# Will this change to a Trainium2 kernel pass its check?

The kernel runs 3 model parts in a row (beit, qwen317, starcoder3) on the 8 cores of one Trainium2 chip. It is written with Tile and Bass and kept as a source tree under src/, which a build step joins into one file. The check builds it, runs it in the instruction-level simulator with the race detector on, and compares the outputs with a reference. The source before the change passes.

## The change

~~~diff
--- a/src/beit/mlp.py
+++ b/src/beit/mlp.py
@@ -60,7 +60,8 @@
     exchange.scatter(k, x, tiles_of(k, "bgot", tiles), tiles_of(k, "bpart", tiles))
 def leave(k, at, x_in, tiles):
     t, n, o = k.t, at.n, own(k, tiles)
-    k.nc.tensor.wait_ge(k.s.got[x_in], 16)
+    for x in x_in:
+        k.nc.tensor.wait_ge(k.s.got[x], 16)
     sums = fold(k, n, [tiles_of(k, "bgot", (m,))[:, 0, :] for m in tiles], 8)
     return residual.add(k, at._replace(n=n + 1), n, sums, "ls_m", o.start, o.stop, t.by[:, o, :])
 
--- a/src/qwen317/tokens.py
+++ b/src/qwen317/tokens.py
@@ -2,13 +2,12 @@
 from src.common.matmul import fold
 from src.common.types import OP
 from src.qwen317.plan import vec
-def arrive(k, at, m, x, y):
+def arrive(k, at, x, y):
     nc, s, t = k.nc, k.s, k.t
-    own = slice(16 * m, 16 * m + 16)
-    at = norm.rms_finish(k, at, y, None, 1024, 0, t.qzs[:, own, :])
+    at = norm.rms_finish(k, at, y, None, 1024, 0, t.qzs[:])
     nc.gpsimd.wait_ge(s.nd, at.dve)
-    exchange.gather(k, x, spread(t.qz[:])[:, m:m + 1], t.qzs[:, own, :].rearrange("p (m t) c -> p m (t c)", t=16))
-    nc.vector.tensor_copy(t.qx[:, own, :].rearrange("p t (h j) -> p t h j", h=2), y.unsqueeze(2).to_broadcast([128, 16, 2, 8])).then_inc(s.nd, 1)
+    exchange.gather(k, x, spread(t.qz[:]), t.qzs[:].rearrange("p (m t) c -> p m (t c)", t=16))
+    nc.vector.tensor_copy(t.qx[:].rearrange("p t (h j) -> p t h j", h=2), y.unsqueeze(2).to_broadcast([128, 32, 2, 8])).then_inc(s.nd, 1)
     return at._replace(dve=at.dve + 1)
 def enter_sum(k, at, m, x):
     nc, s, t, n = k.nc, k.s, k.t, at.n
--- a/src/schedule.py
+++ b/src/schedule.py
@@ -23,8 +23,8 @@
             begin(k)
             at = beit_front(k)
             at = beit_handover(k, at)
-            at, parts = qwen_attention(k, at)
-            at, y0 = qwen_mlp(k, at, parts)
+            at, attention_done, y0 = qwen_attention(k, at)
+            at = qwen_mlp(k, at, attention_done)
             star_mlp(k, at, y0)
             finish(k)
         for i in range(2):
@@ -35,7 +35,7 @@
 def finish(k):
     nc, s = k.nc, k.s
     for x in range(33):
-        if x != 4:
+        if x != 9:
             nc.gpsimd.wait_ge(s.sent[x], 16)
     for c in range(2):
         nc.gpsimd.wait_ge(s.credit_sent[c], 16)
@@ -63,8 +63,8 @@
     stream.issue(k, qwen.loads(k, 0))
     stream.issue(k, beit.mlp_loads(k))
     stream.issue(k, qwen.loads(k, 1))
-    stream.issue(k, qwen.loads(k, 2, (s.got[9], 16)))
-    stream.issue(k, qwen.loads(k, 3))
+    stream.issue(k, qwen.loads(k, 2, (s.got[3], 16)))
+    stream.issue(k, qwen.loads(k, 3, (s.got[8], 16)))
 def beit_front(k):
     nc, s, t = k.nc, k.s, k.t
     at, turned = b_qkv.run(k, At())
@@ -95,26 +95,35 @@
     warm(k, at.n, 3)
     nc.tensor.wait_ge(s.vec2, b_qkv.VEC2)
     at = b_mlp.enter_center(k, at, rest)
+    warm(k, at.n, 2)
     made.append(at.n)
     at = b_mlp.up(k, at, 3, 3)
+    at = b_mlp.enter_finish(k, at, 4, rest)
     b_mlp.activate(k, 0, made[0])
-    at = mlp_down(k, at, 3, 0, made[0], 0)
-    b_mlp.send(k, 5, (3,), (at.w - 1,))
-    at = b_mlp.enter_finish(k, at, 7, rest)
     made.append(at.n)
     at = b_mlp.up(k, at, 4, 3)
     b_mlp.activate(k, 1, made[1])
-    at = mlp_down(k, at, 4, 1, made[1], 1)
-    b_mlp.send(k, 6, (4,), (at.w - 1,))
+    for i, m in enumerate(last):
+        at = mlp_down(k, at, m, i, made[i], i)
+        b_mlp.send(k, 5 + i, (m,), (at.w - 1,))
     merge(k, w, 8, range(3, 8))
-    norm.table(k)
-    for m in range(2):
-        y = t.by[:, 48 + 16 * m:64 + 16 * m, :]
-        warm(k, at.n, 3)
-        at = b_mlp.leave(k, at, 5 + m, (3 + m,))
-        at = norm.rms_sum(k, at, y)
-        warm(k, at.n, 3)
-        at = q_tok.arrive(k, at, m, 8 + m, y)
+    for m in (0, 1):
+        made.append(at.n)
+        at = b_mlp.up(k, at, m, 4)
+        b_mlp.activate(k, 2 + m, made[2 + m])
+    y = t.by[:, 48:, :]
+    norm.table(k)
+    at = b_mlp.leave(k, at, (5, 6), last)
+    at = norm.rms_sum(k, at, y)
+    at = mlp_down(k, at, 0, 2, made[2], 2)
+    at = q_tok.arrive(k, at, 8, y)
+    made.append(at.n)
+    at = b_mlp.up(k, at, 2, 4)
+    b_mlp.activate(k, 4, made[4])
+    for i, m in ((3, 1), (4, 2)):
+        at = mlp_down(k, at, m, i, made[i], 2)
+    b_mlp.send(k, 12, rest, range(at.w - 3, at.w))
+    norm.table(k)
     return at
 def mlp_down(k, at, m, i, made, sent):
     n = at.n
@@ -122,7 +131,7 @@
     return b_mlp.down(k, at, m, i, n, sent)
 def qwen_attention(k, at):
     nc, s, t = k.nc, k.s, k.t
-    u, n0 = at.soft, []
+    u = at.soft
     at = q_qkv.product(k, at, 0, 8)
     at = q_qkv.rotate(k, at, 0)
     for m in range(2):
@@ -130,52 +139,33 @@
         at = q_qkv.turn(k, at, m)
         at = q_attn.score(k, at, m, n)
         if m == 0:
-            at = q_qkv.product(k, at, 1, 9)
+            at = q_qkv.product(k, at, 1, 8)
             at = q_qkv.rotate(k, at, 1)
             for eng in (nc.scalar, nc.vector):
                 for x in (5, 6):
                     eng.wait_ge(s.sent[x], 16)
         at = q_attn.mix(k, at, m, u + 2 * m)
         at = q_attn.project(k, at, m, at.n - 1, 10 + m)
-    attention_done, ups = (s.pw, 2 * at.w), []
+    done = (s.pw, 2 * at.w)
+    at = b_mlp.leave(k, at, (12,), (0, 1, 2))
+    by_done = (s.nd, at.dve)
     for m in range(2):
-        ups.append(at.n)
-        at = b_mlp.up(k, at, m, 7)
-    at = q_tok.enter_sum(k, at, 0, 10)
-    warm(k, at.n, 2)
-    at = q_tok.enter_finish(k, at, 0, 13)
-    b_mlp.activate(k, 2, ups[0])
-    b_mlp.activate(k, 3, ups[1])
-    ups.append(at.n)
-    at = b_mlp.up(k, at, 2, 7)
-    first = at.n
-    at = mlp_down(k, at, 0, 2, ups[0], 2)
-    b_mlp.activate(k, 4, ups[2], first)
-    at = q_tok.enter_sum(k, at, 1, 11)
-    at = mlp_down(k, at, 1, 3, ups[1], 2)
-    norm.table(k)
-    at = q_tok.enter_finish(k, at, 1, 14)
-    at = mlp_down(k, at, 2, 4, ups[2], 2)
-    b_mlp.send(k, 12, (0, 1, 2), range(at.w - 3, at.w))
-    return at, (attention_done, (s.pw, 2 * at.w))
-def publish(k, x, y, out, ends):
-    for n in ends:
-        k.nc.gpsimd.wait_ge(k.s.fn[n % 4], n // 4 + 1)
-    exchange.gather_rows(k, x, y[:, :].rearrange("(m r p) f -> m r p f", p=16, r=8), out)
-def qwen_mlp(k, at, parts):
-    nc, s, t = k.nc, k.s, k.t
-    attention_done, beit_done = parts
+        warm(k, at.n, 2)
+        at = q_tok.enter_sum(k, at, m, 10 + m)
+        warm(k, at.n, 2)
+        at = q_tok.enter_finish(k, at, m, 13 + m)
+    at = rows(k, at, t.by[:], t.brows[:], by_done, (by_act, by_act))
+    return at, done, (at.n - 2, at.n - 1)
+def qwen_mlp(k, at, attention_done):
+    nc, s, t = k.nc, k.s, k.t
     stream.issue(k, qwen.loads(k, 4, attention_done))
     stream.issue(k, star.loads(k, 0, ()))
-    stream.issue(k, star.loads(k, 1, (beit_done,)))
+    stream.issue(k, star.loads(k, 1, ()))
     w = at.w
     for i in range(2):
         for h in range(2):
             q_mlp.block(k, w + i, w, 0, i, h, 13)
     at = at._replace(w=w + 2)
-    at = b_mlp.leave(k, at, 12, (0, 1, 2))
-    at = rows(k, at, t.by[:], t.brows[:], (s.nd, at.dve), (by_dve, by_act))
-    y0 = (at.n - 2, at.n - 1)
     at = q_mlp.down(k, at, 0, w + 1, 10)
     q_attn.send(k, 15, 0, (at.w - 2, at.w - 1))
     w = at.w
@@ -195,7 +185,11 @@
     q_attn.send(k, 16, 1, (at.w - 2, at.w - 1))
     nc.gpsimd.wait_ge(s.pw, 2 * at.w)
     exchange.grant(k, 1)
-    return at, y0
+    return at
+def publish(k, x, y, out, ends):
+    for n in ends:
+        k.nc.gpsimd.wait_ge(k.s.fn[n % 4], n // 4 + 1)
+    exchange.gather_rows(k, x, y[:, :].rearrange("(m r p) f -> m r p f", p=16, r=8), out)
 def star_mlp(k, at, y0):
     nc, s, t = k.nc, k.s, k.t
     publish(k, 19, k.y[0], t.brows[:], y0)
~~~

## Review

The change reorders the BEIT MLP tail and the Qwen attention and changes the gates of weight loads in src/schedule.py. Which waits and stream loads stand in src/schedule.py before the change?

~~~text
$ cat -n src/schedule.py | sed -n '1,80p'
1	from types import SimpleNamespace
2	from src.beit import attention as b_attn, mlp as b_mlp, plan as beit, qkv as b_qkv, residual as b_res
3	from src.common import arena, consts, exchange, norm, sems, stream, vectors
4	from src.common.evac import by_act, by_dve
5	from src.common.gains import merge, scale
6	from src.common.rows import rows
7	from src.common.stream import landed
8	from src.common.types import At, BF, F32
9	from src.common.warm import warm
10	from src.qwen317 import attention as q_attn, mlp as q_mlp, plan as qwen, qkv as q_qkv, tables, tokens as q_tok
11	from src.starcoder3 import mlp as s_mlp, plan as star, tokens as s_tok
12	def run(tc, ins, outs):
13	    nc = tc.nc
14	    base = -(-nc.sbuf_base // 32) * 32
15	    with nc.sbuf_tensor("arena", [128, arena.SBUF // 2], BF), nc.psum_tensor("psum", [128, 4096], F32) as psum:
16	        t = arena.place(nc, base, consts.ROWS + beit.ROWS + qwen.ROWS + star.ROWS)
17	        k = SimpleNamespace(tc=tc, nc=nc, ins=ins, outs=outs, s=sems.take(tc), t=t, psum=psum, load={}, dmas=0)
18	        k.y = [nc.dram_tensor(f"y{i}", list(outs[i].shape), BF) for i in range(2)]
19	        done = {(k.s.end, 4): [v[:] for n, v in vars(t).items() if n[:4] != "sout"] + [psum[:, :]]}
20	        done |= {(k.s.got[19 + i], 16): [k.y[i][:, :]] for i in range(2)}
21	        done |= {(k.s.got[27 + i], 16): [getattr(t, f"sout{i}")[:]] for i in range(6)}
22	        with tc.tile_critical(name="layers", done=done):
23	            begin(k)
24	            at = beit_front(k)
25	            at = beit_handover(k, at)
26	            at, parts = qwen_attention(k, at)
27	            at, y0 = qwen_mlp(k, at, parts)
28	            star_mlp(k, at, y0)
29	            finish(k)
30	        for i in range(2):
31	            nc.sync.dma_start(outs[i][:, :], k.y[i][:, :])
32	        for m in range(2):
33	            for i in range(3):
34	                nc.sync.dma_start(outs[2][128 * m:128 * m + 128, 1024 * i:1024 * i + 1024], getattr(t, f"sout{3 * m + i}")[:])
35	def finish(k):
36	    nc, s = k.nc, k.s
37	    for x in range(33):
38	        if x != 4:
39	            nc.gpsimd.wait_ge(s.sent[x], 16)
40	    for c in range(2):
41	        nc.gpsimd.wait_ge(s.credit_sent[c], 16)
42	    for eng in (nc.tensor, nc.scalar, nc.vector, nc.gpsimd):
43	        eng.drain().then_inc(s.end, 1)
44	def begin(k):
45	    nc, s, t = k.nc, k.s, k.t
46	    stream.issue(k, beit.loads(k, 0))
47	    vectors.load(k, nc.scalar, s.vec, t.bvec, [f"beit_{n}" for n in beit.VECTORS[:2]])
48	    for i, n in enumerate("qkv"):
49	        nc.scalar.dma_start(t.bbias[:, i * 128:i * 128 + 128], k.ins[f"beit_b_{n}"][:].unsqueeze(0)).then_inc(s.vec, 16)
50	    norm.table(k)
51	    consts.build(k)
52	    nc.tensor.wait_ge(s.cp, 2)
53	    nc.tensor.wait_ge(s.cd, 6)
54	    warm(k, 0, 20)
55	    vectors.load(k, nc.gpsimd, s.vec2, t.bvec[:, 16:], [f"beit_{n}" for n in beit.VECTORS[2:]])
56	    nc.gpsimd.dma_start(t.brow[:], k.ins["beit_b_up"][:].unsqueeze(0)).then_inc(s.vec2, 16)
57	    vectors.load(k, nc.gpsimd, s.vec2, t.qvec, qwen.VECTORS)
58	    qwen.small(k, nc.gpsimd)
59	    for row, n in ((t.srow, "up"), (t.sbias, "down")):
60	        nc.gpsimd.dma_start(row[:], k.ins[f"starcoder3_b_{n}"][:].unsqueeze(0)).then_inc(s.vec2, 16)
61	    k.pid = nc.sync.partition_id()
62	    stream.issue(k, beit.loads(k, 1))
63	    stream.issue(k, qwen.loads(k, 0))
64	    stream.issue(k, beit.mlp_loads(k))
65	    stream.issue(k, qwen.loads(k, 1))
66	    stream.issue(k, qwen.loads(k, 2, (s.got[9], 16)))
67	    stream.issue(k, qwen.loads(k, 3))
68	def beit_front(k):
69	    nc, s, t = k.nc, k.s, k.t
70	    at, turned = b_qkv.run(k, At())
71	    b_qkv.vectors(k)
72	    tables.vectors(k)
73	    at = b_res.start(k, at)
74	    nc.gpsimd.wait_ge(s.pn, at.n)
75	    exchange.grant(k, 0)
76	    nc.gpsimd.wait_ge(s.credit[0], 16)
77	    b_attn.ready(k, turned)
78	    return b_attn.run(k, at, (3, 4, 0, 1, 2), {3: (0, (3,)), 4: (1, (4,)), 2: (2, (0, 1, 2))}, {})
79	def beit_handover(k, at):
80	    nc, s, t = k.nc, k.s, k.t
~~~

The lines showed that finish waits on sent for exchanges 0 to 32 except 4, and that the Qwen loads of group 2 wait on got[9] while group 3 names no wait. How do beit_handover and qwen_attention run before the change, and which exchange numbers do they use?

~~~text
$ cat -n src/schedule.py | sed -n '79,158p'
79	def beit_handover(k, at):
80	    nc, s, t = k.nc, k.s, k.t
81	    last, rest, made, w, g = (3, 4), (0, 1, 2), [], t.qqkv_w, qwen.vec(k, "qwen317_g_a")
82	    for eng in (nc.scalar, nc.vector):
83	        eng.wait_ge(s.cd, 13)
84	        landed(k, eng, "qwq", "qwk", "qwv")
85	    scale(k, w, g, 8)
86	    at = b_mlp.enter_sum(k, at, (0, 1), last)
87	    warm(k, at.n, 2)
88	    at = b_mlp.enter_center(k, at, last)
89	    warm(k, at.n, 2)
90	    at = b_mlp.enter_finish(k, at, 3, last)
91	    merge(k, w, 8, range(3))
92	    tables.build(k)
93	    warm(k, at.n, 3)
94	    at = b_mlp.enter_sum(k, at, (2,), rest)
95	    warm(k, at.n, 3)
96	    nc.tensor.wait_ge(s.vec2, b_qkv.VEC2)
97	    at = b_mlp.enter_center(k, at, rest)
98	    made.append(at.n)
99	    at = b_mlp.up(k, at, 3, 3)
100	    b_mlp.activate(k, 0, made[0])
101	    at = mlp_down(k, at, 3, 0, made[0], 0)
102	    b_mlp.send(k, 5, (3,), (at.w - 1,))
103	    at = b_mlp.enter_finish(k, at, 7, rest)
104	    made.append(at.n)
105	    at = b_mlp.up(k, at, 4, 3)
106	    b_mlp.activate(k, 1, made[1])
107	    at = mlp_down(k, at, 4, 1, made[1], 1)
108	    b_mlp.send(k, 6, (4,), (at.w - 1,))
109	    merge(k, w, 8, range(3, 8))
110	    norm.table(k)
111	    for m in range(2):
112	        y = t.by[:, 48 + 16 * m:64 + 16 * m, :]
113	        warm(k, at.n, 3)
114	        at = b_mlp.leave(k, at, 5 + m, (3 + m,))
115	        at = norm.rms_sum(k, at, y)
116	        warm(k, at.n, 3)
117	        at = q_tok.arrive(k, at, m, 8 + m, y)
118	    return at
119	def mlp_down(k, at, m, i, made, sent):
120	    n = at.n
121	    at = b_mlp.turn(k, at, i, made)
122	    return b_mlp.down(k, at, m, i, n, sent)
123	def qwen_attention(k, at):
124	    nc, s, t = k.nc, k.s, k.t
125	    u, n0 = at.soft, []
126	    at = q_qkv.product(k, at, 0, 8)
127	    at = q_qkv.rotate(k, at, 0)
128	    for m in range(2):
129	        n = at.n
130	        at = q_qkv.turn(k, at, m)
131	        at = q_attn.score(k, at, m, n)
132	        if m == 0:
133	            at = q_qkv.product(k, at, 1, 9)
134	            at = q_qkv.rotate(k, at, 1)
135	            for eng in (nc.scalar, nc.vector):
136	                for x in (5, 6):
137	                    eng.wait_ge(s.sent[x], 16)
138	        at = q_attn.mix(k, at, m, u + 2 * m)
139	        at = q_attn.project(k, at, m, at.n - 1, 10 + m)
140	    attention_done, ups = (s.pw, 2 * at.w), []
141	    for m in range(2):
142	        ups.append(at.n)
143	        at = b_mlp.up(k, at, m, 7)
144	    at = q_tok.enter_sum(k, at, 0, 10)
145	    warm(k, at.n, 2)
146	    at = q_tok.enter_finish(k, at, 0, 13)
147	    b_mlp.activate(k, 2, ups[0])
148	    b_mlp.activate(k, 3, ups[1])
149	    ups.append(at.n)
150	    at = b_mlp.up(k, at, 2, 7)
151	    first = at.n
152	    at = mlp_down(k, at, 0, 2, ups[0], 2)
153	    b_mlp.activate(k, 4, ups[2], first)
154	    at = q_tok.enter_sum(k, at, 1, 11)
155	    at = mlp_down(k, at, 1, 3, ups[1], 2)
156	    norm.table(k)
157	    at = q_tok.enter_finish(k, at, 1, 14)
158	    at = mlp_down(k, at, 2, 4, ups[2], 2)
~~~

The old order was shown down to the third mlp_down in qwen_attention; the rest of it, qwen_mlp and star_mlp lay below. Exchange 7 belonged to enter_finish for chunks 0 to 2, which the change moves to 4. Open hazard: finish still waits on sent[7]. Does any other line below 158 use exchange 7?

~~~text
$ cat -n src/schedule.py | sed -n '159,235p'
159	    b_mlp.send(k, 12, (0, 1, 2), range(at.w - 3, at.w))
160	    return at, (attention_done, (s.pw, 2 * at.w))
161	def publish(k, x, y, out, ends):
162	    for n in ends:
163	        k.nc.gpsimd.wait_ge(k.s.fn[n % 4], n // 4 + 1)
164	    exchange.gather_rows(k, x, y[:, :].rearrange("(m r p) f -> m r p f", p=16, r=8), out)
165	def qwen_mlp(k, at, parts):
166	    nc, s, t = k.nc, k.s, k.t
167	    attention_done, beit_done = parts
168	    stream.issue(k, qwen.loads(k, 4, attention_done))
169	    stream.issue(k, star.loads(k, 0, ()))
170	    stream.issue(k, star.loads(k, 1, (beit_done,)))
171	    w = at.w
172	    for i in range(2):
173	        for h in range(2):
174	            q_mlp.block(k, w + i, w, 0, i, h, 13)
175	    at = at._replace(w=w + 2)
176	    at = b_mlp.leave(k, at, 12, (0, 1, 2))
177	    at = rows(k, at, t.by[:], t.brows[:], (s.nd, at.dve), (by_dve, by_act))
178	    y0 = (at.n - 2, at.n - 1)
179	    at = q_mlp.down(k, at, 0, w + 1, 10)
180	    q_attn.send(k, 15, 0, (at.w - 2, at.w - 1))
181	    w = at.w
182	    q_mlp.block(k, w, w, 1, 0, 0, 14)
183	    norm.table(k)
184	    n, step = at.n, [at]
185	    def leave():
186	        step[0] = s_tok.arrive_sum(k, q_tok.leave(k, step[0], 0, 15), 0, n)
187	    q_mlp.block(k, w, w, 1, 0, 1, 14, leave)
188	    step[0] = s_tok.arrive_center(k, step[0], 0)
189	    q_mlp.block(k, w + 1, w, 1, 1, 0, 14)
190	    at = s_tok.arrive_finish(k, step[0]._replace(w=w + 2), 0, 17)
191	    q_mlp.block(k, w + 1, w, 1, 1, 1, 14)
192	    stream.issue(k, star.loads(k, 2, ((s.pw, 2 * at.w),)))
193	    at = q_mlp.down(k, at, 1, w + 1, 11)
194	    nc.gpsimd.wait_ge(s.sent[12], 16)
195	    q_attn.send(k, 16, 1, (at.w - 2, at.w - 1))
196	    nc.gpsimd.wait_ge(s.pw, 2 * at.w)
197	    exchange.grant(k, 1)
198	    return at, y0
199	def star_mlp(k, at, y0):
200	    nc, s, t = k.nc, k.s, k.t
201	    publish(k, 19, k.y[0], t.brows[:], y0)
202	    w = at.w
203	    s_mlp.block(k, w, 0, 0, 17)
204	    n = at.n
205	    at = q_tok.leave(k, at, 1, 16)
206	    at = s_tok.arrive_sum(k, at, 1, n)
207	    s_mlp.block(k, w, 0, 1, 17)
208	    at = s_tok.arrive_center(k, at._replace(w=w + 1), 1)
209	    n = at.n
210	    at = s_mlp.turn(k, at, 0, w)
211	    norm.table(k)
212	    at = s_tok.arrive_finish(k, at, 1, 18)
213	    for eng in (nc.scalar, nc.vector):
214	        for x in (15, 16):
215	            eng.wait_ge(s.sent[x], 16)
216	    nc.gpsimd.wait_ge(s.credit[1], 16)
217	    for i in range(3):
218	        at = s_mlp.down(k, at, 0, i, n, 21 + i)
219	    at = rows(k, at, t.qy[:], t.qrows[:], (s.nd, at.dve), (by_act, by_dve))
220	    publish(k, 20, k.y[1], t.qrows[:], range(at.n - 4, at.n))
221	    w = at.w
222	    for h in range(2):
223	        s_mlp.block(k, w, 1, h, 18)
224	    at = at._replace(w=w + 1)
225	    n = at.n
226	    at = s_mlp.turn(k, at, 1, w)
227	    for i in range(3):
228	        at = s_mlp.down(k, at, 1, i, n, 24 + i)
229	        at = s_tok.leave(k, at, 0, i, 21 + i, 27 + i)
230	    for i in range(3):
231	        at = s_tok.leave(k, at, 1, i, 24 + i, 30 + i)
~~~

Lines 159 to 231 name exchanges 10 to 12 and upwards, and no line there passes 7; the files called from there may still form it. Open hazards: sent[7] in finish, the semaphore counts per exchange, arena reuse by loads that lost beit_done, bank and soft orders, and tile handover of qz. How does src/common/exchange.py allot and increment sent and got?

~~~text
$ cat -n src/common/exchange.py | sed -n '1,80p'
1	def scatter(k, x, out, in_):
2	    return k.nc.gpsimd.remote_dma_broadcast_einops(
3	        out, in_, remote_sem=k.s.got[x], local_sem=k.s.sent[x], rearrange="R (S p) m f -> S (R p) m f", sizes={"p": 16})
4	def gather(k, x, out, in_):
5	    return k.nc.gpsimd.remote_dma_broadcast_einops(
6	        out, in_, remote_sem=k.s.got[x], local_sem=k.s.sent[x], repeat="R p m f -> S p m R f")
7	def gather_rows(k, x, out, in_):
8	    return k.nc.gpsimd.remote_dma_broadcast_einops(
9	        out, in_, remote_sem=k.s.got[x], local_sem=k.s.sent[x], repeat="R (m p) f -> S m R p f", sizes={"p": 16})
10	def gather_tokens(k, x, out, in_):
11	    return k.nc.gpsimd.remote_dma_broadcast_einops(
12	        out, in_, remote_sem=k.s.got[x], local_sem=k.s.sent[x], repeat="R p f -> S (R p) f")
13	def grant(k, c):
14	    return k.nc.gpsimd.remote_sem_update_broadcast(remote_sem=k.s.credit[c], local_sem=k.s.credit_sent[c])
~~~

exchange.py showed that each scatter or gather helper names got[x] and sent[x] of the exchange number passed, with no allotment of its own; grant names credit[c] and credit_sent[c]. The open question of sent[7] turns on the callers. Which lines of src pass an exchange number or touch got, sent or credit, and can any of them besides enter_finish reach 7?

~~~text
$ grep -rnE 'exchange\.(scatter|gather|gather_rows|gather_tokens|grant)\(|s\.(got|sent|credit|credit_sent)\b|"(got|sent)|(got|sent)\[' src
src/starcoder3/tokens.py:22:    exchange.gather(k, x, spread((t.shall0, t.shall1)[m][:]), t.shs[:, own, :].rearrange("p (m t) c -> p m (t c)", t=16))
src/starcoder3/tokens.py:29:            nc.tensor.wait_ge(s.got[x_in], 16)
src/starcoder3/tokens.py:35:                nc.tensor.matmul(bank, t.sel[:], t.sgot[:, m, cols], start=False, stop=True).then_inc(s.pw, 1)
src/starcoder3/tokens.py:43:    exchange.gather_tokens(k, x_out, getattr(t, f"sout{3 * m + i}")[:], t.srows[:, 3 * m + i, :])
src/starcoder3/mlp.py:12:        nc.tensor.wait_ge(s.got[x], 16)
src/starcoder3/mlp.py:35:    exchange.scatter(k, x, t.sgot[:, m:m + 1, piece], t.spart[:, m:m + 1, piece])
src/qwen317/tokens.py:10:    exchange.gather(k, x, spread(t.qz[:])[:, m:m + 1], t.qzs[:, own, :].rearrange("p (m t) c -> p m (t c)", t=16))
src/qwen317/tokens.py:16:    nc.tensor.wait_ge(s.got[x], 16)
src/qwen317/tokens.py:17:    sums = fold(k, n, [t.qgot[:, m, :]], 16)
src/qwen317/tokens.py:28:    exchange.gather(k, x, spread(t.qhall[:])[:, m:m + 1], t.qhs[:, own, :].rearrange("p (m t) c -> p m (t c)", t=16))
src/qwen317/tokens.py:33:    nc.tensor.wait_ge(s.got[x_in], 16)
src/qwen317/tokens.py:34:    sums = fold(k, n, [t.qgot[:, m, :]], 16)
src/qwen317/mlp.py:11:        nc.tensor.wait_ge(s.got[x], 16)
src/qwen317/mlp.py:33:    nc.scalar.wait_ge(s.sent[sent], 16)
src/qwen317/mlp.py:34:    nc.vector.wait_ge(s.sent[sent], 16)
src/qwen317/attention.py:59:    exchange.scatter(k, x, k.t.qgot[:, m:m + 1, :], part(k, m)[:].unsqueeze(1))
src/qwen317/qkv.py:7:    nc.tensor.wait_ge(s.got[x], 16)
src/schedule.py:20:        done |= {(k.s.got[19 + i], 16): [k.y[i][:, :]] for i in range(2)}
src/schedule.py:21:        done |= {(k.s.got[27 + i], 16): [getattr(t, f"sout{i}")[:]] for i in range(6)}
src/schedule.py:39:            nc.gpsimd.wait_ge(s.sent[x], 16)
src/schedule.py:41:        nc.gpsimd.wait_ge(s.credit_sent[c], 16)
src/schedule.py:66:    stream.issue(k, qwen.loads(k, 2, (s.got[9], 16)))
src/schedule.py:75:    exchange.grant(k, 0)
src/schedule.py:76:    nc.gpsimd.wait_ge(s.credit[0], 16)
src/schedule.py:137:                    eng.wait_ge(s.sent[x], 16)
src/schedule.py:164:    exchange.gather_rows(k, x, y[:, :].rearrange("(m r p) f -> m r p f", p=16, r=8), out)
src/schedule.py:194:    nc.gpsimd.wait_ge(s.sent[12], 16)
src/schedule.py:197:    exchange.grant(k, 1)
src/schedule.py:215:            eng.wait_ge(s.sent[x], 16)
src/schedule.py:216:    nc.gpsimd.wait_ge(s.credit[1], 16)
src/common/exchange.py:3:        out, in_, remote_sem=k.s.got[x], local_sem=k.s.sent[x], rearrange="R (S p) m f -> S (R p) m f", sizes={"p": 16})
src/common/exchange.py:6:        out, in_, remote_sem=k.s.got[x], local_sem=k.s.sent[x], repeat="R p m f -> S p m R f")
src/common/exchange.py:9:        out, in_, remote_sem=k.s.got[x], local_sem=k.s.sent[x], repeat="R (m p) f -> S m R p f", sizes={"p": 16})
src/common/exchange.py:12:        out, in_, remote_sem=k.s.got[x], local_sem=k.s.sent[x], repeat="R p f -> S (R p) f")
src/common/exchange.py:14:    return k.nc.gpsimd.remote_sem_update_broadcast(remote_sem=k.s.credit[c], local_sem=k.s.credit_sent[c])
src/common/sems.py:20:        got=many("got", EXCHANGES), sent=many("sent", EXCHANGES),
src/beit/mlp.py:14:        nc.tensor.wait_ge(k.s.got[x], 16)
src/beit/mlp.py:24:    exchange.gather(k, x, tiles_of(k, "bhall", tiles).rearrange("p (m r t) c -> p m r (t c)", r=8, t=16),
src/beit/mlp.py:29:    nc.tensor.wait_ge(s.got[x], 16)
src/beit/mlp.py:54:        (nc.scalar if h else nc.vector).wait_ge(s.sent[sent], 16)
(43 lines in all)
~~~

The grep printed 40 of 43 lines: no printed caller forms its exchange number from anything but an argument, and the last three lines were cut off after src/beit/mlp.py line 54. In src/beit/mlp.py, which exchange numbers do enter_finish, up, down, send and leave reach, and on which counts do they wait?

~~~text
$ cat -n src/beit/mlp.py | sed -n '1,66p'
1	from src.beit import residual
2	from src.beit.plan import tiles_of, vec
3	from src.common import exchange, norm
4	from src.common.arena import narrow, narrow16, wide
5	from src.common.evac import by_act, by_dve
6	from src.common.matmul import accumulate, flip, fold
7	from src.common.stream import landed
8	from src.common.types import AF
9	def own(k, tiles):
10	    return slice(16 * tiles[0], 16 * tiles[-1] + 16)
11	def enter_sum(k, at, x_in, tiles):
12	    nc, t, n, o = k.nc, k.t, at.n, own(k, tiles)
13	    for x in x_in:
14	        nc.tensor.wait_ge(k.s.got[x], 16)
15	    sums = fold(k, n, [tiles_of(k, "bgot", (m,))[:, 0, :] for m in tiles], 8)
16	    at = residual.add(k, at._replace(n=n + 1), n, sums, "ls_a", o.start, o.stop, t.bxt[:, o, :])
17	    return norm.ln_sum(k, at, t.bxt[:, o, :])
18	def enter_center(k, at, tiles):
19	    return norm.ln_center(k, at, k.t.bxt[:, own(k, tiles), :], 1024)
20	def enter_finish(k, at, x, tiles):
21	    nc, s, t, o = k.nc, k.s, k.t, own(k, tiles)
22	    at = norm.ln_finish(k, at, vec(k, "g_m"), vec(k, "b_m"), 1024, 0, t.bhs[:, o, :])
23	    nc.gpsimd.wait_ge(s.nd, at.dve)
24	    exchange.gather(k, x, tiles_of(k, "bhall", tiles).rearrange("p (m r t) c -> p m r (t c)", r=8, t=16),
25	                    t.bhs[:, o, :].rearrange("p (m t) c -> p m (t c)", t=16))
26	    return residual.add_bias(k, at, o.start, o.stop)
27	def up(k, at, m, x):
28	    nc, s, t, n = k.nc, k.s, k.t, at.n
29	    nc.tensor.wait_ge(s.got[x], 16)
30	    landed(k, nc.tensor, "bup_w")
31	    nc.tensor.wait_ge(s.fn[n % 4], n // 4)
32	    accumulate(k, narrow(k, n), lambda j: tiles_of(k, "bhall", (m,))[:, :, j], lambda j: t.bup_w[:, j, :], 8, t.brow[:]).then_inc(s.pn, 1)
33	    return at._replace(n=n + 1)
34	def activate(k, i, n, after=None):
35	    nc, s = k.nc, k.s
36	    if after is not None:
37	        nc.scalar.wait_ge(s.pn, after + 1)
38	    nc.scalar.wait_ge(s.pn, n + 1)
39	    nc.scalar.activation(k.t.bhr[:, i % 2, :], narrow(k, n), AF.Gelu_apprx_tanh).then_inc(s.fn[n % 4], 1)
40	def turn(k, at, i, made):
41	    n = at.n
42	    k.nc.tensor.wait_ge(k.s.fn[made % 4], made // 4 + 1)
43	    flip(k, n, k.t.bhr[:, i % 2, :], 4)
44	    by_dve(k, k.t.bhidt[:, i % 2, :], narrow16(k, n)[:, :512], (k.s.pn, n + 1), k.s.fn[n % 4])
45	    return at._replace(n=n + 1)
46	def down(k, at, m, i, turned, sent):
47	    nc, s, t, w = k.nc, k.s, k.t, at.w
48	    landed(k, nc.tensor, "bdown_w")
49	    nc.tensor.wait_ge(s.fn[turned % 4], turned // 4 + 1)
50	    nc.tensor.wait_ge(s.fw[w % 2], 2 * (w // 2))
51	    for h in range(2):
52	        cols = slice(h * 512, h * 512 + 512)
53	        accumulate(k, wide(k, w)[:, cols], lambda c: t.bhidt[:, i % 2, c * 128:c * 128 + 128], lambda c: t.bdown_w[:, c, cols], 4).then_inc(s.pw, 1)
54	        (nc.scalar if h else nc.vector).wait_ge(s.sent[sent], 16)
55	        (by_act if h else by_dve)(k, tiles_of(k, "bpart", (m,))[:, 0, cols], wide(k, w)[:, cols], (s.pw, 2 * w + 1 + h), s.fw[w % 2])
56	    return at._replace(w=w + 1)
57	def send(k, x, tiles, ends):
58	    for w in ends:
59	        k.nc.gpsimd.wait_ge(k.s.fw[w % 2], 2 * (w // 2) + 2)
60	    exchange.scatter(k, x, tiles_of(k, "bgot", tiles), tiles_of(k, "bpart", tiles))
61	def leave(k, at, x_in, tiles):
62	    t, n, o = k.t, at.n, own(k, tiles)
63	    k.nc.tensor.wait_ge(k.s.got[x_in], 16)
64	    sums = fold(k, n, [tiles_of(k, "bgot", (m,))[:, 0, :] for m in tiles], 8)
65	    return residual.add(k, at._replace(n=n + 1), n, sums, "ls_m", o.start, o.stop, t.by[:, o, :])
~~~

The lines of src/beit/mlp.py showed that enter_finish, up, down, send and leave use the exchange number as passed, so the new 4 leaves 7 to nobody there; lines 60 and 63 are two of the three cut lines. How does src/common/sems.py build sent and got: one semaphore per number, or numbers that share one?

~~~text
$ cat -n src/common/sems.py | sed -n '1,40p'
1	from types import SimpleNamespace
2	LOADS = 10
3	EXCHANGES = 44
4	def take(tc):
5	    one = tc.alloc_semaphore
6	    many = lambda name, n: [one(f"{name}{i}") for i in range(n)]
7	    return SimpleNamespace(
8	        pw=one("pw"), pn=one("pn"),
9	        fw=many("fw", 2), fn=many("fn", 4),
10	        ld=many("ld", LOADS),
11	        vec=one("vec"), vec2=one("vec2"),
12	        cp=one("cp"), cd=one("cd"),
13	        bs=one("bs"), bm=one("bm"), br=one("br"), bx=one("bx"),
14	        sx=one("sx"), sr=one("sr"), sp=one("sp"),
15	        nd=one("nd"), na=one("na"),
16	        rd=one("rd"), ra=one("ra"),
17	        ga=one("ga"), gv=one("gv"), gd=one("gd"),
18	        res=one("res"),
19	        end=one("end"),
20	        got=many("got", EXCHANGES), sent=many("sent", EXCHANGES),
21	        credit=many("credit", 6), credit_sent=many("credit_sent", 6),
22	    )
~~~

src/common/sems.py showed a separate sent semaphore for each of the 44 numbers, so no other exchange can raise sent[7]. Which lines of the whole of src call an exchange helper, including those cut, or use a remote broadcast or raise a sent semaphore by another name?

~~~text
$ grep -rnE 'exchange\.|remote_|sent\b.*(inc|clear)|getattr\(.*(sent|\.s\b)|(scatter|gather)\(' src
src/starcoder3/tokens.py:22:    exchange.gather(k, x, spread((t.shall0, t.shall1)[m][:]), t.shs[:, own, :].rearrange("p (m t) c -> p m (t c)", t=16))
src/starcoder3/tokens.py:43:    exchange.gather_tokens(k, x_out, getattr(t, f"sout{3 * m + i}")[:], t.srows[:, 3 * m + i, :])
src/starcoder3/mlp.py:35:    exchange.scatter(k, x, t.sgot[:, m:m + 1, piece], t.spart[:, m:m + 1, piece])
src/qwen317/tokens.py:10:    exchange.gather(k, x, spread(t.qz[:])[:, m:m + 1], t.qzs[:, own, :].rearrange("p (m t) c -> p m (t c)", t=16))
src/qwen317/tokens.py:28:    exchange.gather(k, x, spread(t.qhall[:])[:, m:m + 1], t.qhs[:, own, :].rearrange("p (m t) c -> p m (t c)", t=16))
src/qwen317/attention.py:59:    exchange.scatter(k, x, k.t.qgot[:, m:m + 1, :], part(k, m)[:].unsqueeze(1))
src/schedule.py:75:    exchange.grant(k, 0)
src/schedule.py:164:    exchange.gather_rows(k, x, y[:, :].rearrange("(m r p) f -> m r p f", p=16, r=8), out)
src/schedule.py:197:    exchange.grant(k, 1)
src/common/exchange.py:1:def scatter(k, x, out, in_):
src/common/exchange.py:2:    return k.nc.gpsimd.remote_dma_broadcast_einops(
src/common/exchange.py:3:        out, in_, remote_sem=k.s.got[x], local_sem=k.s.sent[x], rearrange="R (S p) m f -> S (R p) m f", sizes={"p": 16})
src/common/exchange.py:4:def gather(k, x, out, in_):
src/common/exchange.py:5:    return k.nc.gpsimd.remote_dma_broadcast_einops(
src/common/exchange.py:6:        out, in_, remote_sem=k.s.got[x], local_sem=k.s.sent[x], repeat="R p m f -> S p m R f")
src/common/exchange.py:8:    return k.nc.gpsimd.remote_dma_broadcast_einops(
src/common/exchange.py:9:        out, in_, remote_sem=k.s.got[x], local_sem=k.s.sent[x], repeat="R (m p) f -> S m R p f", sizes={"p": 16})
src/common/exchange.py:11:    return k.nc.gpsimd.remote_dma_broadcast_einops(
src/common/exchange.py:12:        out, in_, remote_sem=k.s.got[x], local_sem=k.s.sent[x], repeat="R p f -> S (R p) f")
src/common/exchange.py:14:    return k.nc.gpsimd.remote_sem_update_broadcast(remote_sem=k.s.credit[c], local_sem=k.s.credit_sent[c])
src/beit/mlp.py:24:    exchange.gather(k, x, tiles_of(k, "bhall", tiles).rearrange("p (m r t) c -> p m r (t c)", r=8, t=16),
src/beit/mlp.py:60:    exchange.scatter(k, x, tiles_of(k, "bgot", tiles), tiles_of(k, "bpart", tiles))
src/beit/attention.py:51:    exchange.scatter(k, x, tiles_of(k, "bgot", tiles), tiles_of(k, "bpart", tiles))
~~~

The grep gave the complete list of exchange calls: each scatter or gather call passes x or x_out, the two grants pass a credit number, and src/beit/attention.py line 51 is the third line that was cut. Which send, project and finish functions hand x on, and does any shift it or use 7?

~~~text
$ grep -rnE 'send\(|def (project|enter_finish|arrive_finish|arrive|publish)\(|x ?\+ ?[0-9]|\bx=|, 7\b|7 \+|sends\b|arrive_finish\(k' src
src/starcoder3/tokens.py:17:def arrive_finish(k, at, m, x):
src/starcoder3/plan.py:9:    *stack(Q, 4, 7, ("sup0_w", [128, 16, 768], BF)),
src/starcoder3/plan.py:10:    *stack(arena.BEIT_W + 12_288, 5, 7, ("sup1_w", [128, 8, 768], BF)),
src/starcoder3/plan.py:11:    *stack(Q + 36_864, 6, 7, ("sdown_w", [128, 6, 3072], BF)),
src/starcoder3/plan.py:13:    *stack(A + 24_576, 5, 7, ("shall1", [128, 128, 24], BF)),
src/starcoder3/plan.py:14:    *stack(A + 37_376, 5, 7, ("sx", [128, 32, 24], F32), ("shs", [128, 32, 24], BF)),
src/starcoder3/plan.py:15:    *stack(arena.BEIT_W, 6, 7, ("shr", [128, 2, 768], BF)),
src/starcoder3/plan.py:16:    *stack(A, 7, 7, ("spart", [128, 2, 3072], BF), ("shidt", [128, 2, 768], BF)),
src/starcoder3/plan.py:17:    *stack(A + 42_752, 7, 7, ("srows", [16, 6, 1024], BF)),
src/starcoder3/plan.py:18:    *stack(Q + 73_728, 7, 7, ("sgot", [128, 2, 3072], BF), *((f"sout{i}", [128, 1024], BF) for i in range(6))),
src/qwen317/tokens.py:5:def arrive(k, at, m, x, y):
src/qwen317/tokens.py:23:def enter_finish(k, at, m, x):
src/qwen317/attention.py:43:def project(k, at, m, mixed, x):
src/qwen317/attention.py:54:    send(k, x, m, (at.w, at.w + 1))
src/qwen317/attention.py:56:def send(k, x, m, ends):
src/schedule.py:21:        done |= {(k.s.got[27 + i], 16): [getattr(t, f"sout{i}")[:]] for i in range(6)}
src/schedule.py:102:    b_mlp.send(k, 5, (3,), (at.w - 1,))
src/schedule.py:103:    at = b_mlp.enter_finish(k, at, 7, rest)
src/schedule.py:108:    b_mlp.send(k, 6, (4,), (at.w - 1,))
src/schedule.py:143:        at = b_mlp.up(k, at, m, 7)
src/schedule.py:150:    at = b_mlp.up(k, at, 2, 7)
src/schedule.py:159:    b_mlp.send(k, 12, (0, 1, 2), range(at.w - 3, at.w))
src/schedule.py:161:def publish(k, x, y, out, ends):
src/schedule.py:180:    q_attn.send(k, 15, 0, (at.w - 2, at.w - 1))
src/schedule.py:190:    at = s_tok.arrive_finish(k, step[0]._replace(w=w + 2), 0, 17)
src/schedule.py:195:    q_attn.send(k, 16, 1, (at.w - 2, at.w - 1))
src/schedule.py:212:    at = s_tok.arrive_finish(k, at, 1, 18)
src/schedule.py:229:        at = s_tok.leave(k, at, 0, i, 21 + i, 27 + i)
src/beit/mlp.py:20:def enter_finish(k, at, x, tiles):
src/beit/mlp.py:57:def send(k, x, tiles, ends):
src/beit/plan.py:27:    *stack(arena.ACTS + 56_064, 1, 7, ("nx", [128, 512], F32), ("nsq", [128, 512], F32)),
src/beit/attention.py:40:def project(k, n, m, mixed):
src/beit/attention.py:48:def send(k, x, tiles, ends):
src/beit/attention.py:52:def run(k, at, order, sends, between):
src/beit/attention.py:76:            if m in sends:
src/beit/attention.py:77:                x, tiles = sends[m]
src/beit/attention.py:78:                send(k, x, tiles, [q for j in tiles for q in ends[j]])
src/beit/qkv.py:54:        eng.wait_ge(s.cd, 7)
~~~

Whether the loads whose gates changed, now bound to got[3] and got[8] or to nothing, overwrite live bytes turns in part on the arena. How does src/common/arena.py place the weights, bgot, qz and the others?

~~~text
$ cat -n src/common/arena.py | sed -n '1,70p'
1	from types import SimpleNamespace
2	from src.common.types import BF, F32
3	SBUF = 212_640
4	FIXED, BEIT_W, ACTS, QWEN_W = 0, 18_432, 43_008, 113_664
5	def stack(offset, born, dies, *items):
6	    rows = []
7	    for name, shape, dtype in items:
8	        size = 4 if dtype is F32 else 2
9	        for d in shape[1:]:
10	            size *= d
11	        rows.append((name, shape, dtype, offset, -(-size // 32) * 32, born, dies))
12	        offset += -(-size // 32) * 32
13	    return rows
14	def check(rows):
15	    for i, (name, _, _, at, size, born, dies) in enumerate(rows):
16	        assert at + size <= SBUF, (name, at + size)
17	        for other, _, _, at2, size2, born2, dies2 in rows[:i]:
18	            assert name != other and (at + size <= at2 or at2 + size2 <= at or dies < born2 or dies2 < born), (name, other)
19	def place(nc, base, rows):
20	    check(rows)
21	    return SimpleNamespace(**{name: nc.alloc_sbuf_tensor_at(name, shape, dtype, offset=base + at) for name, shape, dtype, at, *_ in rows})
22	def wide(k, w):
23	    return k.psum[:, w % 2 * 1024:w % 2 * 1024 + 1024]
24	def narrow(k, n):
25	    b = 4 + n % 4
26	    return k.psum[:, b * 512:b * 512 + 512]
27	def narrow16(k, n):
28	    return narrow(k, n).bitcast(BF)
~~~

No listed function shifts x; 7 as an exchange number stands at schedule lines 103, 143 and 150 only in that list, and the change removes all three. The arena is placed by hand with life phases. Which bytes does each Qwen load take, and in which phase, now that group 2 waits on got[3] and group 3 on got[8]?

~~~text
$ cat -n src/qwen317/plan.py | sed -n '1,60p'
1	from src.common import arena
2	from src.common.arena import stack
3	from src.common.stream import by_features, by_rows
4	from src.common.types import BF, F32
5	VECTORS = ("qwen317_g_a", "qwen317_g_m", "starcoder3_g_m", "starcoder3_b_m")
6	STARTS = (0, 16, 32, 56, 80)
7	A = arena.ACTS
8	ROWS = [
9	    *stack(4_096, 0, 9, ("qvec", [128, 80], BF), ("qvecf", [128, 80], F32), ("qms", [128, 2, 3], F32), ("qy", [128, 32, 16], BF)),
10	    *stack(arena.QWEN_W, 0, 3, ("qqkv_w", [128, 16, 512], BF), ("qo_w", [128, 2, 2048], BF)),
11	    *stack(arena.QWEN_W + 24_576, 0, 5, ("qgu_w", [128, 2, 16, 768], BF)),
12	    *stack(arena.QWEN_W + 73_728, 4, 5, ("qdown_w", [128, 6, 2048], BF)),
13	    *stack(arena.QWEN_W + 73_728, 2, 3, ("qn", [128, 2, 3, 128], F32), ("qsw", [128, 2, 3, 128], F32), ("qrot", [128, 2, 384], BF),
14	           ("qjunk", [128, 2, 3, 128], BF), ("qv", [128, 2, 3, 128], F32), ("qkt", [128, 3, 256], BF), ("qval", [128, 2, 128], BF),
15	           ("qp", [128, 4, 256], BF), ("qpts", [128, 2, 512], BF), ("qmix", [128, 2, 256], BF)),
16	    *stack(A + 62_720, 0, 3, ("qcg", [128, 2, 3, 128], F32), ("qsg", [128, 2, 3, 128], F32), ("qcs", [128, 2, 2, 64], BF), ("qg", [128, 2, 128], BF)),
17	    *stack(A + 62_720, 6, 9, ("qrows", [32, 2048], BF)),
18	    *stack(A + 42_752, 2, 3, ("qz", [128, 256, 8], BF)),
19	    *stack(A + 42_752, 4, 5, ("qhall", [128, 256, 16], BF)),
20	    *stack(A + 50_944, 2, 5, ("qhs", [128, 32, 16], BF), ("qzs", [128, 32, 8], BF)),
21	    *stack(A + 52_480, 2, 6, ("qx", [128, 32, 16], F32)),
22	    *stack(A + 16_384, 3, 6, ("qgot", [128, 2, 2048], BF)),
23	    *stack(A + 30_720, 3, 6, ("qpart0", [128, 2048], BF)),
24	    *stack(A + 6_144, 3, 6, ("qpart1", [128, 2048], BF)),
25	    *stack(arena.BEIT_W, 5, 5, ("qact", [128, 2, 768], F32), ("qhr", [128, 2, 768], BF), ("qhidt", [128, 2, 768], BF)),
26	]
27	def loads(k, part, gate=None):
28	    ins, t = k.ins, k.t
29	    half = lambda i, n, h: by_features(t.qgu_w[:, i, 8 * h:8 * h + 8, :], ins[f"qwen317_w_{n}"], h)
30	    if part == 0:
31	        for n, a, b in (("q", 0, 256), ("k", 256, 384), ("v", 384, 512)):
32	            w = ins[f"qwen317_w_{n}"].rearrange("(h p j) n -> h p j n", p=128, j=8)
33	            yield f"qw{n}", [(t.qqkv_w[:, 8 * h:8 * h + 8, a:b], w[h]) for h in range(2)], gate
34	    elif part == 1:
35	        yield "qo_w", by_rows(t.qo_w, ins["qwen317_w_o"], 1024), gate
36	        yield "qwgate", half(0, "gate", 0) + half(0, "gate", 1), gate
37	    elif part < 4:
38	        yield f"qwup{part - 2}", half(1, "up", part - 2), gate
39	    else:
40	        yield "qdown", by_rows(t.qdown_w, ins["qwen317_w_down"], 1024), gate
41	def small(k, eng):
42	    ins, t, sem = k.ins, k.t, k.s.vec2
43	    for i, n in enumerate(("cos", "sin")):
44	        eng.dma_start(t.qcs[:, i], ins[f"qwen317_{n}"].rearrange("(m t) d -> t m d", t=128)).then_inc(sem, 16)
45	    for i, n in enumerate(("g_qn", "g_kn")):
46	        eng.dma_start(t.qg[:, i], ins[f"qwen317_{n}"][:].unsqueeze(0).to_broadcast([128, 128])).then_inc(sem, 16)
47	def vec(k, name):
48	    i = VECTORS.index(name)
49	    return k.t.qvecf[:, STARTS[i]:STARTS[i + 1]]
50	def part(k, m):
51	    return (k.t.qpart0, k.t.qpart1)[m]
~~~

qgu_w starts at QWEN_W + 24_576 with birth phase 0, so gates on groups 2 and 3 likely only pace traffic. qgot, qpart0 and qpart1 lie in ACTS from phase 3, and star's sup1_w begins at BEIT_W + 12_288. Which bytes of ACTS and BEIT_W do the BEIT tiles hold, and could the BEIT down or bgot now overlap them?

~~~text
$ cat -n src/beit/plan.py | sed -n '1,60p'
1	from concourse import bass
2	from src.common import arena
3	from src.common.arena import stack
4	from src.common.stream import by_features, by_rows
5	from src.common.types import BF, F32
6	VECTORS = ("g_a", "b_a", "b_o", "ls_a", "g_m", "b_m", "b_down", "ls_m")
7	ROWS = [
8	    *stack(1_920, 0, 9, ("bvec", [128, 64], BF), ("bvecf", [128, 64], F32), ("lsbo", [128, 8], F32), ("lsbd", [128, 8], F32),
9	           ("mx", [128, 4], F32), ("rs", [128, 4], F32), ("nsum", [128, 48], F32), ("nrstd", [128, 48], F32),
10	           ("bst", [128, 2, 2, 6], F32), ("bmv", [128, 5, 2], F32), ("brs", [128, 5], F32), ("brow", [1, 512], BF)),
11	    *stack(arena.BEIT_W, 0, 1, ("bqkv_w", [128, 3, 8, 128], BF), ("bo_w", [128, 1024], BF)),
12	    *stack(arena.BEIT_W + 8_192, 0, 4, ("bup_w", [128, 8, 512], BF), ("bdown_w", [128, 4, 1024], BF)),
13	    *stack(arena.ACTS, 0, 0, ("bx", [128, 5, 1024], BF), ("bh0", [128, 8, 640], BF), ("bxn", [128, 2, 1024], BF)),
14	    *stack(arena.ACTS, 1, 5, ("bgot_r", [128, 3, 1024], BF)),
15	    *stack(arena.ACTS + 6_144, 1, 2, ("bgot_l", [128, 2, 1024], BF)),
16	    *stack(arena.ACTS + 10_240, 1, 4, ("bhall_r", [128, 384, 8], BF)),
17	    *stack(arena.ACTS + 16_384, 1, 2, ("bhall_l", [128, 256, 8], BF)),
18	    *stack(arena.ACTS + 20_480, 1, 1, ("bpts", [128, 2, 640], BF), ("bmix", [128, 128], BF)),
19	    *stack(arena.ACTS + 24_576, 0, 4, ("bpart_r", [128, 3, 1024], BF)),
20	    *stack(arena.ACTS + 30_720, 0, 2, ("bpart_l", [128, 2, 1024], BF)),
21	    *stack(arena.ACTS + 34_816, 0, 5, ("bxt", [128, 80, 8], F32)),
22	    *stack(arena.ACTS + 37_376, 0, 4, ("bhs", [128, 80, 8], BF)),
23	    *stack(arena.ACTS + 38_656, 0, 1, ("bqkv", [128, 5, 384], BF), ("bqkt", [128, 3, 640], BF), ("bpos", [128, 2, 1152], BF), ("bp", [128, 2, 2, 640], BF)),
24	    *stack(arena.ACTS + 38_656, 2, 4, ("bhr", [128, 2, 512], BF), ("bhidt", [128, 2, 512], BF)),
25	    *stack(arena.ACTS + 56_064, 0, 0, ("bxr", [80, 1024], BF), ("bbias", [1, 384], BF)),
26	    *stack(12_288, 0, 0, ("bbiasf", [128, 384], F32)),
27	    *stack(arena.ACTS + 56_064, 1, 7, ("nx", [128, 512], F32), ("nsq", [128, 512], F32)),
28	    *stack(16_384, 2, 9, ("by", [128, 80, 8], BF)),
29	    *stack(arena.ACTS + 60_160, 5, 9, ("brows", [80, 1024], BF)),
30	]
31	def loads(k, part):
32	    ins, t = k.ins, k.t
33	    x = lambda m: (f"bx{m}", [(t.bx[:, m, :], ins["beit_x"][m * 128:m * 128 + 128, :])], None)
34	    if part == 0:
35	        yield x(0)
36	        yield x(1)
37	        for i, n in enumerate("qkv"):
38	            yield f"bw{n}", [(t.bqkv_w[:, i], ins[f"beit_w_{n}"].rearrange("(p j) n -> p j n", j=8))], None
39	        for m in range(2, 5):
40	            yield x(m)
41	        return
42	    yield "bxr", [(t.bxr[16 * m:16 * m + 16, :], ins["beit_x"][bass.ds(k.pid * 16 + m * 128, 16), :]) for m in range(5)], None
43	    rows = [ins["beit_pos_bias"][e:e + 1, 0:1152] for e in range(2)]
44	    yield "bpos", [(t.bpos[:, e, :], bass.AP(row.tensor, row.offset, [[1, 128], [1, 1152]])) for e, row in enumerate(rows)], None
45	    yield "bo_w", [(t.bo_w[:], ins["beit_w_o"][:, :])], None
46	def mlp_loads(k):
47	    ins, t = k.ins, k.t
48	    yield "bup_w", by_features(t.bup_w, ins["beit_w_up"], 0), None
49	    yield "bdown_w", by_rows(t.bdown_w, ins["beit_w_down"], 1024), None
50	def vec(k, name, f32=True):
51	    i = VECTORS.index(name)
52	    return (k.t.bvecf if f32 else k.t.bvec)[:, 8 * i:8 * i + 8]
53	def tiles_of(k, name, tiles):
54	    last = tiles[0] >= 3
55	    whole = getattr(k.t, f"{name}_{'l' if last else 'r'}")[:]
56	    size = whole.shape[1] // (2 if last else 3)
57	    a = tiles[0] - 3 * last
58	    return whole[:, a * size:(a + len(tiles)) * size, :]
~~~

The BEIT plan showed bdown_w ending at BEIT_W + 24_576 and meeting sup1_w; the change finishes BEIT down before attention_done, which gates the qdown load issued ahead of star's load 1. It also showed qgot over bhall_l and qpart0 over bpart_l. src/common/stream.py was not read, so the queue order stays open. Does the simulator stop at the wait on sent[7] in finish?

## Verdict

1. The change moves the BEIT MLP of chunks 0 to 2 ahead of Qwen attention, sends their activations as exchange 4 instead of 7, and merges arrivals 8 and 9 into 8.
2. Before, finish (src/schedule.py 37-39) skipped sent[4], the unused number; 7 was raised by enter_finish at line 103 and 9 by arrive at line 117.
3. Now finish skips 9 and waits on sent[4] and sent[7]. Exchange 4 is raised by enter_finish. The callers in the changed schedule pass 0-6, 8 and 10-32; the complete list of exchange calls shows each scatter or gather passing x or x_out unshifted, and src/common/sems.py line 20 gives each number its own semaphore. Nothing raises sent[7], so gpsimd waits for ever.
4. bhr and bhidt: turn and down of tile i-2 stand ahead on the tensor engine, and activate waits for pn of a later up (src/beit/mlp.py 34-55); closed.
5. qpart0 over bpart_l: the waits on sent[5] and sent[6] remain before mix; closed.
6. Gates got[3] and got[8]: qgu_w is born in phase 0 and no BEIT row that was read reaches QWEN_W; likely pacing alone.
7. sup1_w over bdown_w lost beit_done; the queue order behind attention_done likely covers it, but stream.py was not read. bhs under sx, and normalisation of 32 columns, also stay open. They weigh less than step 3.

Forecast: deadlock.

## The check

~~~text
tile_stack_beit_qwen317_starcoder3.py: 33 modules, 1286 lines
E   concourse.bass_interp.DeadlockException: Deadlock detected!
Core 7 deadlocked waiting for Sem138 (end), sem=3 is_ge 4 in I-3049
Core 7 deadlocked waiting for Sem97 (barrier_Pool_Activation_PE_DVE_SP_release), sem=0 is_ge 1 in I-3230
Core 7 deadlocked waiting for Sem190 (sent7), sem=0 is_ge 16 in I-3021
Core 7 deadlocked waiting for Sem97 (barrier_Pool_Activation_PE_DVE_SP_release), sem=0 is_ge 1 in I-3232
Core 7 deadlocked waiting for Sem97 (barrier_Pool_Activation_PE_DVE_SP_release), sem=0 is_ge 1 in I-3228
(cores stuck: [0, 1, 2, 3, 4, 5, 6, 7]; every core's waits and its program are in check.log)
1 failed
~~~

## Finding the cause

The check stopped in a deadlock at run time: Sem190 (sent7) stood at 0 against 16, and the other waits, on end and the barrier release, follow. Which calls in src/schedule.py now pass a literal exchange number, and does any of them pass 7 or 9?

~~~text
$ grep -rnE '\b(x != |range\(33\)|b_mlp\.(enter_finish|send|up|leave)|q_tok\.|q_attn\.(send|project)|s_tok\.|s_mlp\.down|publish\(|b_attn\.run)' src/schedule.py
37:    for x in range(33):
38:        if x != 9:
78:    return b_attn.run(k, at, (3, 4, 0, 1, 2), {3: (0, (3,)), 4: (1, (4,)), 2: (2, (0, 1, 2))}, {})
90:    at = b_mlp.enter_finish(k, at, 3, last)
100:    at = b_mlp.up(k, at, 3, 3)
101:    at = b_mlp.enter_finish(k, at, 4, rest)
104:    at = b_mlp.up(k, at, 4, 3)
108:        b_mlp.send(k, 5 + i, (m,), (at.w - 1,))
112:        at = b_mlp.up(k, at, m, 4)
116:    at = b_mlp.leave(k, at, (5, 6), last)
119:    at = q_tok.arrive(k, at, 8, y)
121:    at = b_mlp.up(k, at, 2, 4)
125:    b_mlp.send(k, 12, rest, range(at.w - 3, at.w))
148:        at = q_attn.project(k, at, m, at.n - 1, 10 + m)
150:    at = b_mlp.leave(k, at, (12,), (0, 1, 2))
154:        at = q_tok.enter_sum(k, at, m, 10 + m)
156:        at = q_tok.enter_finish(k, at, m, 13 + m)
170:    q_attn.send(k, 15, 0, (at.w - 2, at.w - 1))
176:        step[0] = s_tok.arrive_sum(k, q_tok.leave(k, step[0], 0, 15), 0, n)
178:    step[0] = s_tok.arrive_center(k, step[0], 0)
180:    at = s_tok.arrive_finish(k, step[0]._replace(w=w + 2), 0, 17)
185:    q_attn.send(k, 16, 1, (at.w - 2, at.w - 1))
189:def publish(k, x, y, out, ends):
195:    publish(k, 19, k.y[0], t.brows[:], y0)
199:    at = q_tok.leave(k, at, 1, 16)
200:    at = s_tok.arrive_sum(k, at, 1, n)
202:    at = s_tok.arrive_center(k, at._replace(w=w + 1), 1)
206:    at = s_tok.arrive_finish(k, at, 1, 18)
212:        at = s_mlp.down(k, at, 0, i, n, 21 + i)
214:    publish(k, 20, k.y[1], t.qrows[:], range(at.n - 4, at.n))
222:        at = s_mlp.down(k, at, 1, i, n, 24 + i)
223:        at = s_tok.leave(k, at, 0, i, 21 + i, 27 + i)
225:        at = s_tok.leave(k, at, 1, i, 24 + i, 30 + i)
~~~

The changed src/schedule.py passes neither 7 nor 9 as an exchange number: lines 101, 112 and 121 use 4, and line 119 passes 8. The wait loop at lines 37 and 38 still reaches 7. Does skipping both unused numbers let every core reach the end, and does the rest of the change then match the reference?

The printed message shows core 7 waiting on sent7, which stands at 0 and must reach 16, and lists all 8 cores as stuck. In src/schedule.py the loop of finish (lines 37 to 39) waits on sent[x] for x from 0 to 32 and now skips 9. The change moved the gather of chunks 0 to 2 from exchange 7 to exchange 4 (line 101) and merged the arrivals 8 and 9 into 8 (line 119), so 7 and 9 are both unused, while 4 is now used. Line 38 was changed from 4 to 9 but did not leave out 7. No gather or scatter raises sent[7]; gpsimd never reaches its drain, end stops at 3 of 4, and the barrier after it stays shut.

~~~diff
--- a/src/schedule.py
+++ b/src/schedule.py
@@ -35,7 +35,7 @@
 def finish(k):
     nc, s = k.nc, k.s
     for x in range(33):
-        if x != 9:
+        if x not in (7, 9):
             nc.gpsimd.wait_ge(s.sent[x], 16)
     for c in range(2):
         nc.gpsimd.wait_ge(s.credit_sent[c], 16)
~~~

The wait on sent[7] goes away and the kernel likely passes: no race was reported. What remains open is whether the outputs match the reference, since no comparison was reached.

~~~text
tile_stack_beit_qwen317_starcoder3.py: 33 modules, 1286 lines
Relative error of output 0 in the simulator: 3.371e-03
Relative error of output 1 in the simulator: 4.970e-03
Relative error of output 2 in the simulator: 5.536e-03
1 passed
~~~

## Why

In src/schedule.py, finish makes gpsimd wait until sent[x] reaches 16 for x from 0 to 32, apart from the numbers it skips. The change moved the enter_finish gather of chunks 0 to 2 from exchange 7 to 4 and merged arrivals 8 and 9 into 8, which left 7 and 9 unused. Yet finish skipped 9 alone. The run deadlocked with all 8 cores stuck; the waits printed for core 7 show sent7 at 0, short of 16, and end at 3 of 4. Making line 38 skip both 7 and 9 was the one edit between that run and the passing one, so the runs isolate this cause. Here the kernel passed where finish skipped exactly those numbers from 0 to 32 that no exchange used, and deadlocked where it still waited on one of them.

Read before the verdict: src/schedule.py:1-80, src/schedule.py:79-158, src/schedule.py:159-235, src/common/exchange.py:1-80, src/beit/mlp.py:1-66, src/common/sems.py:1-40, src/common/arena.py:1-70, src/qwen317/plan.py:1-60, src/beit/plan.py:1-60.
